# Will this change to a Trainium2 kernel pass its check?

The kernel runs 3 model parts in a row (pe, gru, lumina) on the 8 cores of one Trainium2 chip. It is written with Tile and Bass and kept as a source tree under src/, which a build step joins into one file. The check builds it, runs it in the instruction-level simulator with the race detector on, and compares the outputs with a reference. The source before the change passes.

## The change

~~~diff
--- a/src/pe/layer.py
+++ b/src/pe/layer.py
@@ -55,6 +55,7 @@
     attention.run(k, projected, s, after_maxes)
     read = mod.keep(k, k.mod)
     k.pe.after(k.dve, read)
+    k.x.arrived(k.sp, "mix2")
     for key, out, in_ in down[4:]:
         k.stream.push(key, out, in_, [(k.pe, k.mod)])
     h2 = output.run(k, own[0].mark, lambda count: warm(k, banks.of("warm_wo"), count))
~~~

## Review

The diff adds one call, k.x.arrived(k.sp, "mix2"), in src/pe/layer.py between k.pe.after(k.dve, read) and the loop over down[4:]. This look opens the file around the hunk: what surrounds the new line, and where else does the file name mix2 or k.x?

~~~text
$ cat -n src/pe/layer.py | sed -n '1,80p'
1	from src.common import banks, consts, tables, vectors
2	from src.common.lines import Batch
3	from src.common.warm import warm
4	from src.gru import layer as gru_layer
5	from src.lumina import layer as lumina_layer
6	from src.lumina import load as lumina_load
7	from src.lumina import mod
8	from src.pe import attention, first, load, mlp, output, project
9	from src.pe.config import TILES
10	class Loads:
11	    def __init__(self, k):
12	        tc = k.tc
13	        self.early, self.late, self.consts, self.qkv = (Batch(tc, n) for n in ("early", "late", "consts", "qkv"))
14	        self.angles, self.own = Batch(tc, "angles"), Batch(tc, "own")
15	        self.x = [Batch(tc, f"x{t}") for t in range(TILES)]
16	def start(k):
17	    loads = Loads(k)
18	    load.x_and_weights(k, loads.x, loads.qkv)
19	    consts.load(k, loads.consts)
20	    tables.use(k, tables.GATES)
21	    vectors.load_early(k, loads.early)
22	    load.angles(k, loads.angles)
23	    vectors.load_late(k, loads.late)
24	    return loads
25	def run(k):
26	    nc, sb = k.nc, k.sb
27	    loads = start(k)
28	    loads.x[TILES - 1].done(k.sp)
29	    up, down = load.up_weights(k), load.down_weights(k)
30	    for key, out, in_ in (*load.output_weights(k), *up[:6]):
31	        k.stream.push(key, out, in_)
32	    projected, s = first.run(k, loads)
33	    k.pe.after(k.act, projected.tables)
34	    k.cols = vectors.turn(k, loads.late, project.BANK_SPARE)
35	    silu = mod.condition(k, (k.pool, k.cols))
36	    own = []
37	    def load_behind_projections():
38	        k.sp.after(k.pe, projected.last)
39	        k.sp.after(k.pe, projected.turns[2, 0].turned)
40	        k.sp.after(k.dve, projected.turns[2, 0].raw)
41	        k.pool.after(k.dve, projected.turns[2, 0].raw)
42	        k.sp.after(k.pool, k.pool.mark(nc.gpsimd.memset(sb.pe_xo[:, 1], 0.0)))
43	        load.own_rows(k, loads.own)
44	        for key, out, in_ in (*lumina_load.mod_weights(k), *up[6:], *down[:4]):
45	            k.stream.push(key, out, in_)
46	    projected.late[1] = load_behind_projections
47	    def after_maxes():
48	        own.append(output.Own(k, loads.own, s.max_ring.read[s.max_ring.count - 1]))
49	        def column(j):
50	            k.mod = mod.columns(k, silu, (j,))
51	        calls = [lambda j=j: column(j) for j in range(9)]
52	        for i, call in enumerate(own[0].calls()):
53	            calls.insert(2 * i, call)
54	        return calls
55	    attention.run(k, projected, s, after_maxes)
56	    read = mod.keep(k, k.mod)
57	    k.pe.after(k.dve, read)
58	    for key, out, in_ in down[4:]:
59	        k.stream.push(key, out, in_, [(k.pe, k.mod)])
60	    h2 = output.run(k, own[0].mark, lambda count: warm(k, banks.of("warm_wo"), count))
61	    tables.use(k, tables.GELU)
62	    mod.send(k, read, h2)
63	    act, x2_mark = mlp.up(k, h2)
64	    tables.use(k, tables.GATES)
65	    for line in (k.act, k.dve):
66	        k.x.departed(line, k.x.sent)
67	    gru_layer.prefetch(k, lumina_load.projection_weights(k))
68	    lumina_layer.prefetch_early(k)
69	    k.gains = mod.gains(k)
70	    entry = gru_layer.Entry(k, gru_layer.small_loads(k, [(k.pe, k.wo_done)]))
71	    angles = lumina_layer.Angles(k)
72	    return mlp.down(k, act, x2_mark, entry.chunk), entry, angles
~~~

The diff's new line calls arrived on k.x with the name mix2. This search over the whole of src/ asks where arrived is defined, who else calls it, and where mix2 is named, so that the senders and waiters of that exchange are listed.

~~~text
$ grep -rnE 'arrived|mix2' src
src/pe/output.py:28:        k.x.arrived(k.pe, f"mix{j}")
src/pe/output.py:47:    k.x.arrived(k.pe, "mix2")
src/schedule.py:38:        k.x.arrived(k.pool, "nall")
src/schedule.py:49:        k.x.arrived(k.pool, "att1")
src/schedule.py:54:            out.arrived(k, k.sp)
src/schedule.py:55:        k.x.arrived(k.sp, "h2b")
src/schedule.py:63:        y2[0].arrived(k, k.sp)
src/schedule.py:66:        y2[1].arrived(k, k.sp)
src/common/stream.py:11:            self.arrived(self.sp, i - most)
src/common/stream.py:24:            self.arrived(line, i)
src/common/stream.py:25:    def arrived(self, line, i):
src/common/results.py:13:    def arrived(self, k, line):
src/common/results.py:15:            k.x.arrived(line, key)
src/common/exchange.py:8:            self.arrived(*behind)
src/common/exchange.py:18:    def arrived(self, line, key):
src/lumina/reduce.py:21:    k.x.arrived(k.pe, f"{key}{half}")
src/lumina/mlp.py:16:            k.x.arrived(k.pe, ("h2a", "h2b")[c // 6])
src/lumina/project.py:57:    k.x.arrived(k.pe, "nall")
src/lumina/mod.py:38:    k.x.arrived(k.dve, "mod")
~~~

The search showed arrived for k.x at line 18 of src/common/exchange.py and mix names only in waits at lines 28 and 47 of src/pe/output.py. This look opens src/common/exchange.py: what does arrived wait on, which semaphore and count, and what does send do with the argument behind at line 8?

~~~text
$ cat -n src/common/exchange.py | sed -n '1,60p'
1	class Exchange:
2	    def __init__(self, tc, nc):
3	        self.tc, self.nc = tc, nc
4	        self.left, self.sent = tc.alloc_semaphore("exchange_left"), 0
5	        self.came = {}
6	    def send(self, key, dst, src, behind=None, **pattern):
7	        if behind:
8	            self.arrived(*behind)
9	        sem = self.tc.alloc_semaphore(f"came_{key}")
10	        self.nc.gpsimd.remote_dma_broadcast_einops(dst, src, sem, self.left, **pattern)
11	        self.sent += self.nc.gpsimd.remote_dma_broadcast_local_sem_inc
12	        self.came[key] = (sem, 16)
13	        return self.sent
14	    def gather(self, key, dst, src, behind=None):
15	        return self.send(key, dst, src, behind, repeat="R p f -> S p R f")
16	    def scatter(self, key, dst, src, behind=None):
17	        return self.send(key, dst, src, behind, rearrange="R p S f -> S p R f")
18	    def arrived(self, line, key):
19	        sem, value = self.came[key]
20	        if line.seen.get(key, 0) < value:
21	            line.e.wait_ge(sem, value)
22	            line.seen[key] = value
23	    def departed(self, line, sent):
24	        if line.seen.get("left", 0) < sent:
25	            line.e.wait_ge(self.left, sent)
26	            line.seen["left"] = sent
~~~

The search listed two waits on the mix names in src/pe/output.py, at lines 28 and 47, but no sender by that literal. This look opens the file: where are these waits placed on the PE line, and what follows them?

~~~text
$ cat -n src/pe/output.py | sed -n '1,75p'
1	from src.common import banks, consts, norm, vectors
2	from src.common.names import ALU, P
3	from src.pe.config import EPS, KC, OWN, WIDTH
4	BANKS, BANK_B, BANKS_OWN, BANKS_NORM, BANKS_NORM_B = (banks.of(name) for name in ("wo", "wo_b", "own", "norm", "norm_b"))
5	A, B = slice(0, P), slice(P, OWN)
6	class Own:
7	    def __init__(self, k, batch, free):
8	        self.k = k
9	        batch.done(k.pe)
10	        k.pe.after(*free)
11	    def calls(self):
12	        return [lambda i=i: self.quarter(i) for i in range(4)]
13	    def quarter(self, i):
14	        k, nc, sb, half = self.k, self.k.nc, self.k.sb, i // 2
15	        ps = sb.bank_bf(BANKS_OWN[half])[:, 0 : 4 * OWN].rearrange("p (k t) -> p k t", k=4)
16	        for c in (2 * i, 2 * i + 1):
17	            nc.tensor.transpose(ps[:, c % 4, 0:P], sb.pe_xo[:, 0, c * P : (c + 1) * P], sb.k_ident[:, :])
18	            inst = nc.tensor.transpose(ps[:, c % 4, P:OWN], sb.pe_xo[:, 1, c * P : (c + 1) * P], sb.k_ident[:, 0:32])
19	        if i % 2:
20	            k.dve.after(k.pe, k.pe.mark(inst))
21	            k.dve.after(k.pool, k.cols)
22	            rows = slice(4 * half, 4 * half + 4)
23	            bias = sb.v_bols[:, rows].unsqueeze(2).broadcast_to([P, 4, OWN])
24	            self.mark = k.dve.mark(nc.vector.tensor_tensor(out=sb.pe_x2e[:, rows], in0=ps, in1=bias, op=ALU.add))
25	def first_tokens(k, x_mark):
26	    nc, sb = k.nc, k.sb
27	    for j in range(2):
28	        k.x.arrived(k.pe, f"mix{j}")
29	    for i in range(2):
30	        k.stream.wait(k.pe, f"w_o{i}")
31	    k.pe.after(k.dve, x_mark)
32	    k.dve.after(k.dve, x_mark)
33	    read, parts = {}, []
34	    for m in range(KC):
35	        ps = sb.bank(BANKS[m % 4])[:, 0:P]
36	        k.pe.after(k.dve, read.get(m - 4))
37	        for r in range(KC):
38	            inst = nc.tensor.matmul(ps, lhsT=sb.w_o[:, r, m * P : (m + 1) * P], rhs=sb.pe_mixall[:, r, A], start=(r == 0), stop=(r == KC - 1))
39	        k.dve.after(k.pe, k.pe.mark(inst))
40	        x = sb.pe_x2e[:, m, A]
41	        read[m] = k.dve.mark(nc.vector.scalar_tensor_tensor(out=x, in0=ps, scalar=vectors.col(k, "pe_ls_a", m), in1=x, op0=ALU.mult, op1=ALU.add))
42	        k.act.after(k.dve, read[m])
43	        parts.append((sb.pe_x2b[:, m, A], k.act, k.act.mark(nc.scalar.copy(sb.pe_x2b[:, m, A], x))))
44	    return read[KC - 1], parts
45	def last_tokens(k):
46	    nc, sb = k.nc, k.sb
47	    k.x.arrived(k.pe, "mix2")
48	    n = OWN - P
49	    ps = sb.bank(BANK_B)[:, 0 : KC * n].rearrange("p (m t) -> p m t", t=n)
50	    for m in range(KC):
51	        for r in range(KC):
52	            w = sb.w_o[:, r, m * P : (m + 1) * P]
53	            inst = nc.tensor.matmul(ps[:, m], lhsT=w, rhs=sb.pe_mixall[:, r, B], start=m + r == 0, stop=r == KC - 1, skip_group_check=True)
54	    k.wo_done = k.pe.mark(inst)
55	    k.dve.after(k.pe, k.wo_done)
56	    x, t, scale = sb.pe_x2e[:, :, B], sb.pe_cb[:, :, :], vectors.col(k, "pe_ls_a", 0, KC).unsqueeze(2).broadcast_to([P, KC, n])
57	    k.dve.chain(nc.vector.tensor_mul(t, ps, scale))
58	    mark = k.dve.mark(nc.vector.tensor_add(x, t, x))
59	    k.act.after(k.dve, mark)
60	    return mark, (k.act, k.act.mark(nc.scalar.copy(sb.pe_x2b[:, :, B], x)))
61	def run(k, x_mark, warm):
62	    sb, eps = k.sb, consts.eps(k, EPS)
63	    mark, parts = first_tokens(k, x_mark)
64	    (last_mark, rounded), ready = last_tokens(k), []
65	    first = norm.feature_norm(
66	        k, sb.pe_x2e[:, :, A], mark, parts, sb.pe_c[:, :, :], sb.pe_sq[:, :, A], sb.pe_rstd[:, 1, A], sb.pe_rstd[:, 0, A], KC, P, WIDTH,
67	        eps, BANKS_NORM, sb.pe_h2[:, :, A], lambda i: vectors.col(k, "pe_g_m", i), lambda i: vectors.col(k, "pe_b_m", i),
68	    )
69	    next(first)
70	    last = norm.short_norm(
71	        k, last_mark, sb.pe_x2e[:, :, B], sb.pe_x2b[:, :, B], rounded, sb.pe_cb[:, :, :], sb.pe_sq[:, :, B], sb.pe_rstd[:, 1, B], sb.pe_rstd[:, 0, B], KC, OWN - P,
72	        WIDTH, eps, BANKS_NORM_B, sb.pe_h2[:, :, B], vectors.col(k, "pe_g_m", 0, KC), vectors.col(k, "pe_b_m", 0, KC), lambda i, m: ready.append((k.dve, m)),
73	    )
74	    next(last)
75	    next(first)
~~~

Line 55 of src/pe/layer.py calls attention.run before the new wait, and the earlier search found no literal sender of mix2. This search asks which lines of src/ build a mix name or send through k.x, so that the sender and its engine are named.

~~~text
$ grep -rnE 'mix|k\.x\.|Exchange' src
src/main.py:4:from src.common.exchange import Exchange
src/main.py:18:        self.stream, self.x = Stream(tc, self.sp), Exchange(tc, nc)
src/pe/output.py:28:        k.x.arrived(k.pe, f"mix{j}")
src/pe/output.py:38:            inst = nc.tensor.matmul(ps, lhsT=sb.w_o[:, r, m * P : (m + 1) * P], rhs=sb.pe_mixall[:, r, A], start=(r == 0), stop=(r == KC - 1))
src/pe/output.py:47:    k.x.arrived(k.pe, "mix2")
src/pe/output.py:53:            inst = nc.tensor.matmul(ps[:, m], lhsT=w, rhs=sb.pe_mixall[:, r, B], start=m + r == 0, stop=r == KC - 1, skip_group_check=True)
src/pe/layer.py:66:        k.x.departed(line, k.x.sent)
src/pe/plan.py:23:    ("pe_mixall", A0 + 49664, (P, 8, 160), BF, "start", "wo"),
src/pe/plan.py:33:    ("pe_mix", A0 + 24768, (P, 8, 160), BF, "att", "wo"),
src/pe/attention.py:76:    s.divided[job] = k.dve.mark(k.nc.vector.tensor_mul(sb.pe_mix[mine, :, own : own + each], src, rec))
src/pe/attention.py:79:        k.x.scatter(f"mix{j}", sb.pe_mixall[:, :, own : own + each], sb.pe_mix[:, :, own : own + each])
src/schedule.py:38:        k.x.arrived(k.pool, "nall")
src/schedule.py:49:        k.x.arrived(k.pool, "att1")
src/schedule.py:55:        k.x.arrived(k.sp, "h2b")
src/schedule.py:62:        k.x.departed(k.pool, k.x.sent)
src/common/results.py:11:        k.x.send(key, self.buf[:, at : at + n], src, repeat="R p f -> S R p f")
src/common/results.py:15:            k.x.arrived(line, key)
src/common/exchange.py:1:class Exchange:
src/lumina/reduce.py:9:    k.x.departed(line, k.send_free)
src/lumina/reduce.py:17:    k.x.scatter(f"{key}{half}", dst, k.sb.l_send[:, :, chunks].rearrange("p s m t -> p s (m t)"), (k.pool, behind))
src/lumina/reduce.py:21:    k.x.arrived(k.pe, f"{key}{half}")
src/lumina/output.py:7:def partials(k, mixed):
src/lumina/output.py:11:        k.pe.after(k.dve, mixed[h])
src/lumina/output.py:19:        nc.tensor.matmul(ps, lhsT=sb.l_w_o[:, 0, cols], rhs=sb.l_mix[:, 0], start=True, stop=False)
src/lumina/output.py:20:        mark = k.pe.mark(nc.tensor.matmul(ps, lhsT=sb.l_w_o[:, 1, cols], rhs=sb.l_mix[:, 1], start=False, stop=True))
src/lumina/output.py:37:        k.x.gather(f"h2{'ab'[half]}", sb.l_h2all[:, :, chunks].rearrange("p r c t -> p r (c t)"), sb.l_h2[:, chunks].rearrange("p c t -> p (c t)"), (k.pool, "att1"))
src/lumina/layer.py:16:    mixed = attention.run(k, turns, v, early.seed, early.make)
src/lumina/layer.py:18:    output.partials(k, mixed)
src/lumina/mlp.py:16:            k.x.arrived(k.pe, ("h2a", "h2b")[c // 6])
src/lumina/mlp.py:30:    k.send_free = k.x.sent
src/lumina/project.py:57:    k.x.arrived(k.pe, "nall")
src/lumina/plan.py:53:    ("l_mix", V0 + 42528, (P, 2, 256), BF, "l_in", "l_wo"),
src/lumina/plan.py:70:HEADS_USE = ("k_mats", "k_minus", "pe_y0", "g_hT", "g_w_o", "g_b_o", "g_yT", "l_qa", "l_ka", "l_va", "l_m2", "l_PT", "l_lnr", "l_rl", "l_mix", "l_w_o", "l_send", "l_recv")
src/lumina/mod.py:35:    k.x.gather("mod", k.sb.l_mod[:, :, :], k.sb.l_modown[:, :])
src/lumina/mod.py:38:    k.x.arrived(k.dve, "mod")
src/lumina/enter.py:29:    k.x.gather("nall", sb.l_nall[:, :, :, :].rearrange("p r c t -> p r (c t)"), sb.l_nT[:, :, :].rearrange("p c t -> p (c t)"), (k.pool, "mod"))
src/lumina/enter.py:43:    k.pool.mark(k.nc.gpsimd.memset(k.sb.l_mix[64:128, 1], 0.0))
src/lumina/attention.py:32:    mixed = {}
src/lumina/attention.py:45:            mixed[h] = k.dve.mark(nc.vector.tensor_mul(sb.l_mix[mine, h // 2], sb.bank(BANKS_OUT[h])[mine, 0:TOKENS], sb.l_rl[mine, slot]))
src/lumina/attention.py:46:    return mixed
~~~

Those lines showed arrived waiting for 16 on the semaphore came_key once per line, with a seen entry, and the mix scatter at line 79 of src/pe/attention.py. This look opens that file: which j are sent before attention.run returns, what must each send wait for, and does any of it follow later SP work?

~~~text
$ cat -n src/pe/attention.py | sed -n '40,119p'
40	    return [lambda t=t: unit(t, 0) for t in range(tiles)], [lambda t=t: unit(t, 1) for t in range(tiles)], finish
41	def units_of(job):
42	    tiles = 512 // CHUNKS[job[0]][3]
43	    return [(job, t, tiles) for t in range(0, TILES, tiles)]
44	def score(k, s, job, t, tiles):
45	    sb, (j, h) = k.sb, job
46	    _, _, t0, n, _, _ = CHUNKS[j]
47	    probs = (sb.pe_PT0, sb.pe_PT1)[h]
48	    if t == 0:
49	        k.pe.after(k.dve, s.rows[job])
50	    free = (k.pe, s.weighed.get((j - 1, h, t + tiles - 1)))
51	    keys = [sb.pe_ka[:, h, u * P : (u + 1) * P] for u in range(t, t + tiles)]
52	    s.scored[job, t] = softmax.score_unit(k, s.score_ring, sb.pe_qa[:, h, t0 : t0 + n], keys, n, SCALE, probs[:, t : t + tiles, 0:n], free)
53	def value(k, s, job, t, tiles):
54	    sb, (j, h) = k.sb, job
55	    n = CHUNKS[j][3]
56	    probs = (sb.pe_PT0, sb.pe_PT1)[h]
57	    if t == 0:
58	        k.pe.after(k.dve, s.divided.get((j - 1, h)))
59	    for u in range(t, t + tiles):
60	        s.weighed[j, h, u] = softmax.value_unit(k, sb.bank(BANKS_OUT[h])[:, 0:n], sb.pe_va[:, u, h * P : h * P + P], probs[:, u, 0:n], s.scored[job, t], u == 0, u == TILES - 1)
61	def invert(k, s, job):
62	    sb, (j, h) = k.sb, job
63	    n = CHUNKS[j][3]
64	    mine, sums = softmax.halves(h == 1)
65	    k.act.after(k.pe, s.weighed[j, h, TILES - 1])
66	    k.act.after(k.dve, s.divided.get((j - 1, h)))
67	    k.act.chain(softmax.log(k, sb.pe_ln[mine, 0:n], sb.bank(BANKS_OUT[h])[sums, 0:n]))
68	    s.inverse[job] = k.act.mark(softmax.inverse(k, sb.pe_rl[mine, 0:n], sb.pe_ln[mine, 0:n]))
69	def divide(k, s, job):
70	    sb, (j, h) = k.sb, job
71	    _, _, _, n, each, own = CHUNKS[j]
72	    mine = softmax.halves(h == 1)[0]
73	    src = sb.bank(BANKS_OUT[h])[mine, 0:n].rearrange("p (c w) -> p c w", w=each)
74	    rec = sb.pe_rl[mine, 0:n].rearrange("p (c w) -> p c w", w=each)
75	    k.dve.after(k.act, s.inverse[job])
76	    s.divided[job] = k.dve.mark(k.nc.vector.tensor_mul(sb.pe_mix[mine, :, own : own + each], src, rec))
77	    if h == 1:
78	        k.pool.after(k.dve, s.divided[job])
79	        k.x.scatter(f"mix{j}", sb.pe_mixall[:, :, own : own + each], sb.pe_mix[:, :, own : own + each])
80	def begin(k, p, n):
81	    for which in range(2):
82	        p.turns[0, which].hold(k.pe)
83	    k.pe.after(k.pool, p.blank)
84	    k.pe.after(k.act, n.copied[TILES - 1])
85	    return State(k)
86	def run(k, p, s, after_maxes):
87	    for i in (1, 2):
88	        p.turns[i, 1].hold(k.pe)
89	    for which in range(2):
90	        k.pe.after(k.act, p.raw[2, which])
91	    k.pe.after(*s.early_ring.read[s.early_ring.count - 1])
92	    tables.use(k, tables.ATTENTION)
93	    maxes = s.maxes
94	    units = [unit for job in JOBS for unit in units_of(job)]
95	    later, last = {}, []
96	    for call in p.beside:
97	        maxes.pop(0)()
98	        call()
99	    beside = len(maxes)
100	    for i in range(len(units) + 2 + LATER[-1]):
101	        if i < len(units):
102	            score(k, s, *units[i])
103	        if i in p.late:
104	            p.late[i]()
105	        while maxes and len(maxes) > beside - (i + 1) * beside / (len(units) - SPARE):
106	            maxes.pop(0)()
107	            if not maxes:
108	                last = after_maxes()
109	        if last:
110	            last.pop(0)()
111	        if 2 <= i < len(units) + 2:
112	            job, t, tiles = units[i - 2]
113	            k.pe.after(k.dve, p.values[2])
114	            value(k, s, job, t, tiles)
115	            if t + tiles == TILES:
116	                later[i + LATER[0]] = lambda job=job: invert(k, s, job)
117	                later[i + LATER[1]] = lambda job=job: divide(k, s, job)
118	        if i in later:
119	            later[i]()
~~~

The loop after the new line pushes down[4:] into k.stream with a wait on (k.pe, k.mod), and the search showed src/common/stream.py calling its own arrived. This look opens that file: which engine issues the pushes, what do they wait for, and what can the new SP wait hold back?

~~~text
$ cat -n src/common/stream.py | sed -n '1,40p'
1	LANES = 6
2	class Stream:
3	    def __init__(self, tc, sp):
4	        self.sp = sp
5	        self.sems = [tc.alloc_semaphore(f"stream_{i}") for i in range(LANES)]
6	        self.count = 0
7	        self.at = {}
8	    def push(self, key, out, in_, free=(), most=LANES):
9	        i, lane = self.count, self.count % LANES
10	        if i >= most:
11	            self.arrived(self.sp, i - most)
12	        for line, mark in free:
13	            self.sp.after(line, mark)
14	        self.sp.e.dma_start(out=out, in_=in_).then_inc(self.sems[lane], 16)
15	        self.at[key] = i
16	        self.count += 1
17	    def pieces(self, key, parts, free=(), most=LANES):
18	        for i, (out, in_) in enumerate(parts):
19	            self.push((key, i), out, in_, free, most)
20	        self.at[key] = self.count - 1, len(parts)
21	    def wait(self, line, key):
22	        last, count = self.at[key] if isinstance(self.at[key], tuple) else (self.at[key], 1)
23	        for i in range(max(last - count + 1, last - LANES + 1), last + 1):
24	            self.arrived(line, i)
25	    def arrived(self, line, i):
26	        lane, value = i % LANES, 16 * (i // LANES + 1)
27	        name = f"stream_{lane}"
28	        if line.seen.get(name, 0) < value:
29	            line.e.wait_ge(self.sems[lane], value)
30	            line.seen[name] = value
~~~

Lines 56 and 62 of src/pe/layer.py call mod.keep and mod.send, and the search showed a gather of mod at line 35 of src/lumina/mod.py. This look opens the file: which engine does the sends, what guards them, and does SP stand in that path?

~~~text
$ cat -n src/lumina/mod.py | sed -n '1,60p'
1	from src.common import banks, vectors
2	from src.common.names import ACT, P
3	from src.lumina.config import GAIN_A, GAIN_M, KC, SHIFT_A
4	BANK = banks.of("mod")
5	def vector(k, which, c=0, count=1):
6	    at = KC * which + c
7	    return k.sb.l_mod[:, :, :].rearrange("p r j -> p (r j)")[:, at : at + count]
8	def condition(k, cols):
9	    nc, sb = k.nc, k.sb
10	    cond = vectors.col(k, "lumina_cond", 0, KC)
11	    k.act.after(*cols)
12	    k.pool.after(*cols)
13	    k.pool.after(k.act, k.act.mark(nc.scalar.activation(out=sb.l_th[:, :], in_=cond, func=ACT.Tanh, scale=0.5)))
14	    k.pool.chain(nc.gpsimd.tensor_mul(sb.l_c0[:, :], sb.l_th[:, :], cond))
15	    k.pool.chain(nc.gpsimd.tensor_add(sb.l_c0[:, :], sb.l_c0[:, :], cond))
16	    return k.pool.mark(nc.gpsimd.tensor_scalar_mul(sb.l_silu[:, :], sb.l_c0[:, :], 0.5))
17	def chunk(k, j, silu):
18	    nc, sb = k.nc, k.sb
19	    k.pe.after(k.pool, silu)
20	    for i in range(3):
21	        k.stream.wait(k.pe, f"l_mod{i}")
22	    for c in range(KC):
23	        inst = nc.tensor.matmul(sb.bank(BANK)[:, j : j + 1], lhsT=sb.l_w_mod[:, c, j * P : (j + 1) * P], rhs=sb.l_silu[:, c : c + 1], start=(c == 0), stop=(c == KC - 1))
24	    return inst
25	def columns(k, silu, blocks):
26	    for j in blocks:
27	        inst = chunk(k, j, silu)
28	    return k.pe.mark(inst)
29	def keep(k, mark):
30	    k.dve.after(k.pe, mark)
31	    return k.dve.mark(k.nc.vector.tensor_add(k.sb.l_modown[:, :], k.sb.bank(BANK)[:, 0:9], vectors.col(k, "lumina_b_mod", 0, 9)))
32	def send(k, read, past):
33	    for line, m in (*past, (k.dve, read)):
34	        k.pool.after(line, m)
35	    k.x.gather("mod", k.sb.l_mod[:, :, :], k.sb.l_modown[:, :])
36	def gains(k):
37	    nc, sb = k.nc, k.sb
38	    k.x.arrived(k.dve, "mod")
39	    nc.vector.tensor_copy(sb.l_sh[:, :], vector(k, SHIFT_A, 0, KC))
40	    nc.vector.tensor_scalar_add(sb.l_g1[:, :], vector(k, GAIN_A, 0, KC), 1.0)
41	    return k.dve.mark(nc.vector.tensor_scalar_add(sb.l_g2[:, :], vector(k, GAIN_M, 0, KC), 1.0))
~~~

The mix scatters go out on gpsimd behind s.divided on DVE, SP issues the stream pushes in order, and mod.send guards Pool with past and read. The arrived helper relies on line.seen and line.e. This search asks which file defines the lines, and where semaphores are cleared, freed or drained at the end.

~~~text
$ grep -rnE 'class |\.seen|alloc_semaphore|clear|free_sem|release|barrier|drain|JOBS =|LATER =|CHUNKS =|tile_critical|priority|TileContext' src
src/main.py:11:class Kern:
src/pe/first.py:12:class First:
src/pe/norm.py:5:class Norm:
src/pe/config.py:8:CHUNKS = ((0, 4, 0, 512, 64, 0), (4, 4, 512, 512, 64, 64), (8, 2, 1024, 256, 32, 128))
src/pe/output.py:6:class Own:
src/pe/layer.py:10:class Loads:
src/pe/mlp.py:49:class RowsOf:
src/pe/project.py:5:class Fold:
src/pe/project.py:33:class Chunks:
src/pe/attention.py:6:JOBS = [(j, h) for j in range(len(CHUNKS)) for h in range(2)]
src/pe/attention.py:9:LATER = (1, 3)
src/pe/attention.py:10:class State:
src/gru/output.py:4:class Output:
src/gru/layer.py:16:class Entry:
src/gru/layer.py:35:class Early:
src/gru/steps.py:8:class Steps:
src/common/arena.py:16:class Arena:
src/common/sections.py:7:        fin = k.tc.alloc_semaphore(f"fin_{name}")
src/common/sections.py:9:    with k.tc.tile_critical(name=name, done=done):
src/common/lines.py:1:class Line:
src/common/lines.py:4:        self.sem = tc.alloc_semaphore(f"line_{name}")
src/common/lines.py:6:        self.seen = {}
src/common/lines.py:16:        if value and self.seen.get(line.name, 0) < value:
src/common/lines.py:18:            self.seen[line.name] = value
src/common/lines.py:19:class Batch:
src/common/lines.py:21:        self.name, self.sem, self.n = name, tc.alloc_semaphore(f"batch_{name}"), 0
src/common/lines.py:27:        if line.seen.get(self.name, 0) < self.n:
src/common/lines.py:29:            line.seen[self.name] = self.n
src/common/stream.py:2:class Stream:
src/common/stream.py:5:        self.sems = [tc.alloc_semaphore(f"stream_{i}") for i in range(LANES)]
src/common/stream.py:28:        if line.seen.get(name, 0) < value:
src/common/stream.py:30:            line.seen[name] = value
src/common/results.py:2:class Rows:
src/common/results.py:6:        self.got = k.tc.alloc_semaphore(f"got_{name}")
src/common/rope.py:2:class Tables:
src/common/rope.py:29:class Turn:
src/common/exchange.py:1:class Exchange:
src/common/exchange.py:4:        self.left, self.sent = tc.alloc_semaphore("exchange_left"), 0
src/common/exchange.py:9:        sem = self.tc.alloc_semaphore(f"came_{key}")
src/common/exchange.py:20:        if line.seen.get(key, 0) < value:
(48 lines in all)
~~~

The send at line 10 of src/common/exchange.py passes two semaphores to remote_dma_broadcast_einops, the key's own and self.left, and the diff makes a second engine wait for 16 on the key's own. This search in the libraries asks how that call raises the remote semaphore and which queue carries it, so that 16 can be judged.

~~~text
$ grep -rnE 'remote_dma_broadcast|remote_dma.*(sem|queue|trigger)' lib/concourse
(library or docs, not printed)
~~~

The first search put class Line in src/common/lines.py and tile_critical in src/common/sections.py; its list stopped at 40 of 48, so it does not settle clears. The library search pointed to bass.py lines 811 to 830. This look opens src/common/lines.py: does after copy seen between lines, so the new SP wait could remove a later wait?

~~~text
$ cat -n src/common/lines.py | sed -n '1,32p'
1	class Line:
2	    def __init__(self, tc, engine, name):
3	        self.e, self.name = engine, name
4	        self.sem = tc.alloc_semaphore(f"line_{name}")
5	        self.n = 0
6	        self.seen = {}
7	    def mark(self, inst):
8	        inst.then_inc(self.sem, 1)
9	        self.n += 1
10	        return self.n
11	    def chain(self, inst):
12	        value = self.mark(inst)
13	        self.after(self, value)
14	        return value
15	    def after(self, line, value):
16	        if value and self.seen.get(line.name, 0) < value:
17	            self.e.wait_ge(line.sem, value)
18	            self.seen[line.name] = value
19	class Batch:
20	    def __init__(self, tc, name):
21	        self.name, self.sem, self.n = name, tc.alloc_semaphore(f"batch_{name}"), 0
22	    def load(self, engine, out, in_):
23	        engine.dma_start(out=out, in_=in_).then_inc(self.sem, 16)
24	        self.n += 16
25	        return self
26	    def done(self, line):
27	        if line.seen.get(self.name, 0) < self.n:
28	            line.e.wait_ge(self.sem, self.n)
29	            line.seen[self.name] = self.n
~~~

Line 9 of src/common/sections.py opens tile_critical with a done argument, and line 7 allocates a fin semaphore. This look opens the file: are the engines' instructions one section with a finish count that orders the new SP wait before the end, and does anything there reset a semaphore?

~~~text
$ cat -n src/common/sections.py | sed -n '1,40p'
1	from contextlib import contextmanager
2	@contextmanager
3	def passage(k, name, uses, rows=(), sends=()):
4	    lines = (k.pe, k.act, k.dve, k.pool) if uses else ()
5	    done = {(r.got, 1): [r.buf[:, :, :]] for r in rows}
6	    if uses:
7	        fin = k.tc.alloc_semaphore(f"fin_{name}")
8	        done[fin, len(lines)] = [*k.sb.whole(uses), *(r.buf[:, :, :] for r in sends)]
9	    with k.tc.tile_critical(name=name, done=done):
10	        yield
11	        for line in lines:
12	            line.after(line, line.n)
13	            line.e.nop().then_inc(fin, 1)
~~~

Line.after keeps seen per line without copying, so no later wait is removed. Lines 11 to 13 of src/common/sections.py count finishes for PE, ACT, DVE and Pool, not SP; no reset is shown there. How does the changed kernel come out, with scheduler treatment and the broadcast's increments read only through existing waits?

## Verdict

1. The change adds one SP wait for came_mix2 >= 16 ahead of down[4:]; it removes no instruction, and the stream pushes keep their (k.pe, k.mod) wait (layer.py 58-60, stream.py 10-14).
2. Key: CHUNKS has three entries, so JOBS holds (2, 1). attention.py 100 and 117-119 run its divide before attention.run returns, and line 79 sends mix2; came holds the key.
3. Cycle: on each core, the mix2 send follows Pool's wait on DVE's divide (76-79). These instructions are emitted before the new wait, and attention's waits on marks and loads point to earlier entries. w_o is pushed earlier too (layer.py 30-31), so PE's first tokens need no later SP push. Every core runs the same order, so the SP waits likely all end.
4. Lost wait: seen is per line (lines.py 6-18). PE still waits for mix2 at output.py 47. mod.send keeps its Pool waits on past and read (mod.py 33-35), so the ungated gather is unchanged.
5. Count: send allocates a semaphore per key and stores 16 (exchange.py 9-12). The one send per j gives SP the threshold PE already uses.
6. Open: SP is absent from fin (sections.py 4-13), the scheduler's handling and semaphore reset at the end were not read. schedule.py 55 already has an SP wait on h2b. The cycle weighs most, and it comes out clear: likely a pass, with down[4:] later.

Forecast: passes.

## The check

~~~text
tile_stack_pe_gru_lumina.py: 47 modules, 2147 lines
Relative error of output 0 in the simulator: 2.944e-03
Relative error of output 1 in the simulator: 4.073e-03
Relative error of output 2 in the simulator: 4.555e-03
1 passed
~~~

## What the pass rests on

The check passed, so SP's wait for mix2 ended and raised no race; the output does not say why. Line 9 of src/common/exchange.py gives each key its own semaphore. This search in the libraries asks where SemaphoreRace is defined and what condition on increments and waits it tests.

~~~text
$ grep -rnE 'SemaphoreRace|semaphore race' lib/concourse
(library or docs, not printed)
~~~

The pass does not show what orders the senders of different exchanges. The library search pointed to bass.py lines 811 to 830 for the broadcast that exchange.py calls. This look opens that place: how does the call raise the receiver's semaphore, and may one semaphore serve two sends?

~~~text
$ cat -n lib/concourse/bass.py | sed -n '805,870p'
(library or docs, not printed)
~~~

Those bass.py lines only pass the semaphores on and did not show the increment or a limit on reuse. The other search pointed to race_detector.pyi line 42 for SemaphoreRace. This look opens that stub: what condition on increments, waits and clears does it describe?

~~~text
$ cat -n lib/concourse/race_detector.pyi | sed -n '1,75p'
(library or docs, not printed)
~~~

The earlier library search also pointed to tile.py line 647, which names the broadcast's semaphore increment. This look opens the lines around it: what does Tile require of a semaphore that one section's sends raise and its engines wait on?

~~~text
$ cat -n lib/concourse/tile.py | sed -n '610,685p'
(library or docs, not printed)
~~~

The stub showed SemaphoreRace only as a subclass of RaceCondition. Line 9 of src/common/exchange.py separates mix2 from the ungated mod gather. What does the check report if mod shares mix2's semaphore, with 32 for mod?

The separate semaphore for each key guards the meaning of SP's 16: it counts mix2 arrivals alone. mod.send waits for the sending core's h2, not for another core's SP to pass its mix2 wait, so mod increments can land before that SP wait. With mod on came_mix2, and mod's wait raised to 32, nothing orders those increments with the 16 wait on the receiver. The race detector should likely report a SemaphoreRace on came_mix2, at a PE or SP wait.

~~~diff
--- a/src/common/exchange.py
+++ b/src/common/exchange.py
@@ -6,10 +6,10 @@
     def send(self, key, dst, src, behind=None, **pattern):
         if behind:
             self.arrived(*behind)
-        sem = self.tc.alloc_semaphore(f"came_{key}")
+        sem = self.came["mix2"][0] if key == "mod" else self.tc.alloc_semaphore(f"came_{key}")
         self.nc.gpsimd.remote_dma_broadcast_einops(dst, src, sem, self.left, **pattern)
         self.sent += self.nc.gpsimd.remote_dma_broadcast_local_sem_inc
-        self.came[key] = (sem, 16)
+        self.came[key] = (sem, 32 if key == "mod" else 16)
         return self.sent
     def gather(self, key, dst, src, behind=None):
         return self.send(key, dst, src, behind, repeat="R p f -> S p R f")
~~~

The build likely succeeds, and the run likely ends with SemaphoreRace on came_mix2, because mod increments from other cores can meet the wait for 16 on PE or SP.

~~~text
tile_stack_pe_gru_lumina.py: 47 modules, 2147 lines
E   concourse.bass_interp.WorkerRaceCondition: Worker process crashed during simulation: 1 (exit code 1), 2 (exit code 1), 3 (exit code 1), 4 (exit code 1), 5 (exit code 1), 6 (exit code 1), 7 (exit code 1), 8 (exit code 1)
E   Worker 1 raised bass_rust.SemaphoreRace: core 3 (I-1892) increments semaphore 136:came_mix2 from 18 to 20 and is ordered neither after SP (I-1608)'s wait for it >= 16 nor after core 0 (I-1602) (incremented it to 2), core 6 (I-1602) (incremented it to 4), core 7 (I-1602) (incremented it to 6), core 1 (I-1602) (incremented it to 8), core 3 (I-1602) (incremented it to 10), core 4 (I-1602) (incremented it to 12), core 5 (I-1602) (incremented it to 14), core 2 (I-1602) (incremented it to 16), which that wait counted: on hardware it may land first and be what that wait saw instead.
E   (The other workers' errors are in this exception's `raised`, and on stderr.)
1 failed
~~~

## Why

The added SP wait asks for 16 on came_mix2. In src/pe/attention.py, line 79 emits the mix2 scatter before attention.run returns, so came holds the key and the send precedes the wait in emission order. In src/common/exchange.py, send allocates a semaphore for each key, so that count is mix2's alone, and the changed kernel passed. When mod's gather shared came_mix2, Worker 1 raised SemaphoreRace: core 3's increment from 18 to 20 was ordered neither after SP's wait nor after the eight increments it counted. That bears out the separate semaphores; no run tries the sharing without the added wait, and none isolates why the wait ends.

In these runs, separate semaphores for mix2 and mod held, while a shared came_mix2 failed on an increment ordered neither after SP's wait for 16 nor after the increments it counted.

Read before the verdict: src/pe/layer.py:1-80, src/common/exchange.py:1-60, src/pe/output.py:1-75, src/pe/attention.py:40-119, src/common/stream.py:1-40, src/lumina/mod.py:1-60, src/common/lines.py:1-32, src/common/sections.py:1-40.
